# Will this change to a Trainium2 kernel pass its check?

The kernel runs 3 model parts in a row (unet, mamba780, pythia1b) on the 8 cores of one Trainium2 chip. It is written with Tile and Bass and kept as a source tree under src/, which a build step joins into one file. The check builds it, runs it in the instruction-level simulator with the race detector on, and compares the outputs with a reference. The source before the change passes.

## The change

~~~diff
--- a/src/mamba/config.py
+++ b/src/mamba/config.py
@@ -1,6 +1,7 @@
 POS, CH, INNER = 384, 1536, 3072
 TILES = POS // 128
 IN = CH // 128
+OWN = 10
 HEADS, HEAD = 6, 64
 MINE = HEADS * HEAD
 VAL = MINE // 128
--- a/src/mamba/decay.py
+++ b/src/mamba/decay.py
@@ -1,7 +1,7 @@
 from concourse import mybir
 from src.common.pe import group
 from src.common.pe import turn as turn_tiles
-from src.mamba.config import IN, POS, SEG
+from src.mamba.config import OWN, POS, SEG
 ALU = mybir.AluOpType
 ACT = mybir.ActivationFunctionType
 DT, COL, ROW = 2, 3, 2
@@ -9,7 +9,7 @@
 def project(k, s):
     a, T = k.arena, k.nc.tensor
     for i in range(3):
-        ins = group(T, a.bank[DT][:, 6 * i : 6 * i + 6], ((a["ma.h"][:, c, 128 * i : 128 * i + 128], a["ma.wdt"][:, c, :]) for c in range(IN)))
+        ins = group(T, a.bank[DT][:, 6 * i : 6 * i + 6], ((a["ma.h"][:, c, 128 * i : 128 * i + 128], a["ma.wdt"][:, c, :]) for c in range(OWN)))
     return s.pe.up(ins)
 def steps(k, s, projected):
     nc, a = k.nc, k.arena
--- a/src/mamba/prep.py
+++ b/src/mamba/prep.py
@@ -1,7 +1,7 @@
 from concourse import mybir
 from src.common.norm import rsqrt
 from src.common.warm import busy
-from src.mamba.config import CH, EPS, POS
+from src.mamba.config import CH, EPS, OWN, POS
 from src.mamba.plan import G_A
 ALU = mybir.AluOpType
 ACT = mybir.ActivationFunctionType
@@ -33,15 +33,13 @@
         busy(k, s, 14)
         s.pe.hold(A, turned)
         s.pe.hold(V, turned)
-        for b in (0, 1, 2, 3, 4):
-            for c in (2 * b, 2 * b + 1):
-                src = a.half(b)[:, 384 * (c % 2) : 384 * (c % 2) + POS]
-                for t in (c, c + 10) if c < 2 else (c,):
-                    gain = col[:, G_A + t : G_A + t + 1]
-                    if b in (0, 2, 3):
-                        s.dve.up(V.tensor_scalar(out=h[:, t, :], in0=src, scalar1=gain, scalar2=None, op0=ALU.mult))
-                    else:
-                        s.act.up(A.activation(out=h[:, t, :], in_=src, func=ACT.Copy, scale=gain))
+        s.dve.up(V.tensor_copy(out=h[:, 0:2, :], in_=a.half(0)[:, 0 : 2 * POS].rearrange("p (c t) -> p c t", t=POS)))
+        for c in range(2, OWN):
+            src, gain = a.half(c // 2)[:, 384 * (c % 2) : 384 * (c % 2) + POS], col[:, G_A + c : G_A + c + 1]
+            if c // 2 in (2, 3):
+                s.dve.up(V.tensor_scalar(out=h[:, c, :], in0=src, scalar1=gain, scalar2=None, op0=ALU.mult))
+            else:
+                s.act.up(A.activation(out=h[:, c, :], in_=src, func=ACT.Copy, scale=gain))
         s.act.done(h, *a.bank[0:5])
         s.dve.done(h, *a.bank[0:5])
         squares(2)
--- a/src/mamba/project.py
+++ b/src/mamba/project.py
@@ -2,7 +2,7 @@
 from src.common.pe import group
 from src.common.tables import EXP, SILU, SOFTPLUS, preload
 from src.mamba import decay, mix, plan, prep
-from src.mamba.config import GET, IN, POS, PUT, TAPS, VAL
+from src.mamba.config import GET, OWN, POS, PUT, TAPS, VAL
 ALU = mybir.AluOpType
 ACT = mybir.ActivationFunctionType
 PROJ = (0, 1)
@@ -18,7 +18,7 @@
             bank = a.bank[PROJ[n % 2]]
             if n >= 2:
                 s.dve.hold(T, freed[n - 2])
-            banks.append((bank[:, 0:POS], s.pe.up(group(T, bank[:, 0:POS], ((w[:, c, at : at + 128], h[:, c, :]) for c in range(IN))))))
+            banks.append((bank[:, 0:POS], s.pe.up(group(T, bank[:, 0:POS], ((w[:, c, at : at + 128], h[:, c, :]) for c in range(OWN))))))
         def scale(out):
             bank, n = banks[len(freed)]
             s.pe.hold(V, n)
--- a/src/mamba/setup.py
+++ b/src/mamba/setup.py
@@ -1,7 +1,8 @@
 from concourse import mybir
 from src.common import columns
-from src.mamba.config import TAPS, VAL
-from src.mamba.plan import ROWS, tap
+from src.mamba.config import OWN, TAPS, VAL
+from src.mamba.plan import G_A, ROWS, tap
+ALU = mybir.AluOpType
 ACT = mybir.ActivationFunctionType
 def vectors(k, bank):
     nc, a = k.nc, k.arena
@@ -24,6 +25,19 @@
         s.pe.owns(head, a["ones"], a.bank[bank])
         s.dve.owns(per, skip, na, a.bank[bank])
         s.act.owns(per, na)
+def fold(k):
+    a, V, col = k.arena, k.nc.vector, k.arena["ma.col"]
+    weights = [a["ma." + n] for n in ("wdt", "wu", "wz")]
+    gain = lambda t: col[:, G_A + t : G_A + t + 1]
+    with k.sections.open("ma.fold") as s:
+        for w in weights:
+            for t in (0, 1):
+                s.dve.up(V.tensor_scalar(out=w[:, t, :], in0=w[:, t, :], scalar1=gain(t), scalar2=None, op0=ALU.mult))
+        s.dve.chain(V)
+        for w in weights:
+            for t in (0, 1):
+                s.dve.up(V.scalar_tensor_tensor(out=w[:, t, :], in0=w[:, OWN + t, :], scalar=gain(OWN + t), in1=w[:, t, :], op0=ALU.mult, op1=ALU.add))
+        s.dve.owns(*weights, col)
 def blank(k):
     a, P = k.arena, k.nc.gpsimd
     with k.sections.open("ma.blank") as s:
--- a/src/pythia/finish.py
+++ b/src/pythia/finish.py
@@ -6,24 +6,22 @@
 HALF = IN // 2 * B
 def run(k):
     nc, a = k.nc, k.arena
-    T, A, V, ident, y, rows, every = nc.tensor, nc.scalar, nc.vector, a["ident"], a["py.y"], a["py.rowsout"], a["py.all"]
+    T, A, V, ident, y, rows = nc.tensor, nc.scalar, nc.vector, a["ident"], a["py.y"], a["py.rowsout"]
     flat = lambda t: t[:, :, :].rearrange("p n b -> p (n b)")
-    shares = [flat(a["py.part"])] + [every[:, r, :] for r in range(1, 8)]
     with k.sections.open("py.finish") as s:
-        ready = []
         for h in (0, 1):
-            cols = slice(HALF * h, HALF * h + HALF)
-            s.pe.hold(V, s.pe.up(group(T, a.bank[SUM[h]][:, 0:HALF], ((ident[:, :], share[:, cols]) for share in shares))))
-            ready.append(s.dve.up(V.tensor_tensor(out=flat(y)[:, cols], in0=a.bank[SUM[h]][:, 0:HALF], in1=flat(a["py.xb"])[:, cols], op=ALU.add)))
-        for h in (0, 1):
+            cols, every = slice(HALF * h, HALF * h + HALF), a[f"py.all{h}"]
+            shares = [a[f"py.part{h}"][:, :]] + [every[:, r, :] for r in range(1, 8)]
+            s.pe.hold(V, s.pe.up(group(T, a.bank[SUM[h]][:, 0:HALF], ((ident[:, :], share) for share in shares))))
+            s.dve.hold(T, s.dve.up(V.tensor_tensor(out=flat(y)[:, cols], in0=a.bank[SUM[h]][:, 0:HALF], in1=flat(a["py.xb"])[:, cols], op=ALU.add)))
             half = a.half(TURN[h])
-            s.dve.hold(T, ready[h])
             done = s.pe.up(turn(T, half, (y[:, 8 * h + n, :] for n in range(8)), ident[:, :]))
             e, line = (V, s.dve) if h else (A, s.act)
             s.pe.hold(e, done)
             line.up((V.tensor_copy if h else A.copy)(out=rows[:, 1024 * h : 1024 * h + 1024], in_=half[0:B, :]))
             line.done(rows)
-        s.pe.owns(ident, every, a["py.part"])
+            s.pe.owns(every, a[f"py.part{h}"])
+        s.pe.owns(ident)
         s.act.owns(a.bank[TURN[0]])
         s.dve.owns(a["py.xb"], y, a.bank[TURN[1]], *(a.bank[b] for b in SUM))
         s.pe.owns(y, *(a.bank[b] for b in SUM + TURN))
--- a/src/pythia/layer.py
+++ b/src/pythia/layer.py
@@ -9,8 +9,10 @@
 def outputs(k):
     mlp.outputs(k)
 def last(k):
-    every, part = k.arena["py.all"], k.arena["py.part"]
-    return every[:, :, :], part[:, :, :].rearrange("p n b -> p (n b)"), lambda r: every[:, r, :]
+    def part(h):
+        every = k.arena[f"py.all{h}"]
+        return every[:, :, :], k.arena[f"py.part{h}"][:, :], lambda r: every[:, r, :]
+    return [part(h) for h in (0, 1)]
 def store(k, outs):
     finish.run(k)
     k.nc.scalar.dma_start(out=outs[2][:, :], in_=k.arena["py.rowsout"][:, :])
--- a/src/pythia/mlp.py
+++ b/src/pythia/mlp.py
@@ -4,7 +4,7 @@
 from src.pythia.plan import at
 ALU = mybir.AluOpType
 ACT = mybir.ActivationFunctionType
-HID, OUT = 5, 6
+HID, OUT = 5, (6, 7)
 PARTS = ((0, 3), (3, 8), (8, 8))
 def hidden(k, s, part):
     nc, a = k.nc, k.arena
@@ -27,21 +27,24 @@
         s.act.owns(pre)
 def outputs(k):
     nc, a = k.nc, k.arena
-    T, A, mix, hid, wo, wd, part = nc.tensor, nc.scalar, a["py.mix"], a["py.hid"], a["py.wo"], [a[f"py.wdown{i}"] for i in range(3)], a["py.part"]
-    bank = a.bank[OUT]
+    T, A, mix, hid, wo, wd = nc.tensor, nc.scalar, a["py.mix"], a["py.hid"], a["py.wo"], [a[f"py.wdown{i}"] for i in range(3)]
     with k.sections.open("py.outputs") as s:
-        for n in range(IN):
-            for t in range(UP):
-                piece = max(i for i in range(3) if DOWN[i] <= t)
-                w = wd[piece][:, t - DOWN[piece], 128 * n : 128 * n + 128]
-                T.matmul(bank[:, B * n : B * n + B], lhsT=w, rhs=hid[:, t, :], start=n == t == 0, stop=False, skip_group_check=True)
-        for n in range(IN):
-            for t in range(PART):
-                last = n == IN - 1 and t == PART - 1
-                ins = T.matmul(bank[:, B * n : B * n + B], lhsT=wo[:, t, 128 * n : 128 * n + 128], rhs=mix[:, t, :], start=False, stop=last, skip_group_check=True)
-        s.pe.hold(A, s.pe.up(ins))
-        s.act.up(A.copy(out=part[:, :, :].rearrange("p n b -> p (n b)"), in_=bank[:, 0 : IN * B]))
-        s.act.done(part)
-        s.pe.owns(mix, hid, wo, *wd, bank)
-        s.act.owns(bank)
+        for h in (0, 1):
+            bank, part, tiles = a.bank[OUT[h]], a[f"py.part{h}"], range(IN // 2)
+            cols = lambda n: slice(128 * (IN // 2 * h + n), 128 * (IN // 2 * h + n) + 128)
+            for n in tiles:
+                for t in range(UP):
+                    piece = max(i for i in range(3) if DOWN[i] <= t)
+                    w = wd[piece][:, t - DOWN[piece], cols(n)]
+                    T.matmul(bank[:, B * n : B * n + B], lhsT=w, rhs=hid[:, t, :], start=n == t == 0, stop=False, skip_group_check=True)
+            for n in tiles:
+                for t in range(PART):
+                    last = n == IN // 2 - 1 and t == PART - 1
+                    ins = T.matmul(bank[:, B * n : B * n + B], lhsT=wo[:, t, cols(n)], rhs=mix[:, t, :], start=False, stop=last, skip_group_check=True)
+            s.pe.hold(A, s.pe.up(ins))
+            s.act.up(A.copy(out=part[:, :], in_=bank[:, 0 : IN // 2 * B]))
+            s.act.done(part)
+            s.act.owns(bank)
+            s.pe.owns(bank)
+        s.pe.owns(mix, hid, wo, *wd)
 
--- a/src/pythia/plan.py
+++ b/src/pythia/plan.py
@@ -26,8 +26,8 @@
         ("py.ha", [128, IN, B], BF16), ("py.hm", [128, IN, B], BF16), ("py.q", small, BF16), ("py.k", small, BF16), ("py.vn", small, F32), ("py.kq", small, F32),
         ("py.sT", [128, B], F32), ("py.nm", [B, 1], F32), ("py.tot", [B, 1], F32), ("py.e", [B, PAST + 1], F32), ("py.p", [B, PAST + 1], BF16),
         ("py.pT", [128, B], BF16), ("py.dg", [B, B], BF16), ("py.t", small, F32), ("py.mix", small, BF16), ("py.pre", [128, UP, B], F32), ("py.hid", [128, UP, B], BF16),
-        ("py.xb", [128, IN, B], F32), ("py.part", [128, IN, B], BF16), ("py.y", [128, IN, B], BF16),
+        ("py.xb", [128, IN, B], F32), *((f"py.part{h}", [128, IN // 2 * B], BF16) for h in (0, 1)), ("py.y", [128, IN, B], BF16),
     )
-    a.pack("u", 43136, ("py.all", [128, 8, IN * B], BF16))
+    a.pack("u", 43136, *((f"py.all{h}", [128, 8, IN // 2 * B], BF16) for h in (0, 1)))
     a.pack("kv", 0, ("py.rowsout", [B, 2048], BF16))
 
--- a/src/pythia/setup.py
+++ b/src/pythia/setup.py
@@ -6,8 +6,9 @@
 KEYS = (5, 6, 7)
 def receive(k):
     with k.sections.open("py.receive") as s:
-        s.pool.up(k.nc.gpsimd.memset(k.arena["py.all"][:, :, :], 0.0))
-        s.pool.owns(k.arena["py.all"])
+        for every in (k.arena["py.all0"], k.arena["py.all1"]):
+            s.pool.up(k.nc.gpsimd.memset(every[:, :, :], 0.0))
+            s.pool.owns(every)
 def blank(k):
     with k.sections.open("py.blank") as s:
         turn = k.arena["py.turn"]
--- a/src/schedule.py
+++ b/src/schedule.py
@@ -57,6 +57,7 @@
     unet.attention(k)
     unet.finish(k)
     mamba_setup.vectors(k, 5)
+    mamba_setup.fold(k)
     pythia_setup.turn_keys(k, 1)
     pythia_setup.vectors(k, 3)
     warm(k, "warm5", 4)
@@ -80,7 +81,7 @@
     pythia.project(k)
     pythia.attention(k, lambda s: mamba.finish_rows(k, s))
     pythia.outputs(k)
-    collect(tc, unet.last(k), pythia.last(k), *mamba.last(k))
+    collect(tc, unet.last(k), *pythia.last(k), *mamba.last(k))
     warm(k, "warm6", 18)
     unet.store_last(k, outs)
     mamba.store(k, outs)
~~~

## Review

The diff splits py.all and py.part in halves, adds mamba fold over ma.wdt, ma.wu, ma.wz, and skips tiles 10 and 11 of ma.h. Which lines of src/ place, read or write these tiles, and which define collect, OUT banks and G_A?

~~~text
$ grep -rnE 'py\.(all|part|wdown|rowsout)|ma\.(wdt|wu|wz|h|col)"|G_A|def collect|"ma\.|def pack|OWN' src
src/mamba/mix.py:9:    T, V, uc, vd, dt, half = nc.tensor, nc.vector, a["ma.uc"], a["ma.vd"], a["ma.dt"], a.half(TURN[m % 2])
src/mamba/mix.py:22:    vd, fade = a["ma.vd"], a["ma.fade"]
src/mamba/mix.py:33:    uc, sg, y, y2, yg, col = (a["ma." + n] for n in ("uc", "sg", "y", "y2", "yg", "col"))
src/mamba/mix.py:35:    s.dve.up(V.scalar_tensor_tensor(out=y2[:, m, :], in0=uc[:, m, :], scalar=a["ma.skip"][:, m : m + 1], in1=a.bank[SUM[m]][:, 0:POS], op0=ALU.mult, op1=ALU.add))
src/mamba/tail.py:15:    T, V, y2, yg, wo, ones, pay = nc.tensor, nc.vector, a["ma.y2"], a["ma.yg"], a["ma.wo"], a["ones"], a["ma.pay"]
src/mamba/tail.py:17:    with k.sections.open("ma.partial") as s:
src/mamba/tail.py:32:    T, V, pays, tot, xp, res = nc.tensor, nc.vector, a["ma.pays"], a["ma.tot"], a["xp"], a["ma.res"]
src/mamba/tail.py:34:    with k.sections.open("ma.finish") as s:
src/mamba/tail.py:45:        mid = a["ma.mid"]
src/mamba/layer.py:15:    gather(k.tc, [(a["ma.pays"][:, :, :].bitcast(words), a["ma.pay"][:, :].bitcast(words), "R p n -> S p R n", None)])
src/mamba/layer.py:20:    scatter(k.tc, a["ma.parts"][:, :, :], a["ma.part"][:, :, :, :].rearrange("p s i c -> p (s i c)"), "R p (S x) -> S p R x", stream=ROWS)
src/mamba/layer.py:26:        rows = a[f"ma.y1.{i}"]
src/mamba/layer.py:27:        return rows[:, :], a[f"ma.y1s{i}"][:, :], lambda r: rows[:, GROUP * r : GROUP * r + GROUP]
src/mamba/layer.py:34:            q.dma_start(out=rows(i, slice(0, GROUP)), in_=a[f"ma.y1s{i}"][:, :])
src/mamba/layer.py:36:            q.dma_start(out=rows(i, slice(GROUP, CH)), in_=a[f"ma.y1.{i}"][:, GROUP:CH])
src/mamba/decay.py:12:        ins = group(T, a.bank[DT][:, 6 * i : 6 * i + 6], ((a["ma.h"][:, c, 128 * i : 128 * i + 128], a["ma.wdt"][:, c, :]) for c in range(IN)))
src/mamba/decay.py:16:    V, dt, dta = nc.vector, a["ma.dt"], a["ma.dta"]
src/mamba/decay.py:20:        s.dve.up(V.scalar_tensor_tensor(out=dt[:, i, :], in0=bank[:, 6 * i : 6 * i + 6], scalar=a["ma.rs"][:, i : i + 1], in1=a["ma.per"][:, 12:18], op0=ALU.mult, op1=ALU.add))
src/mamba/decay.py:23:    rate, d3 = a["ma.na"][:, :].unsqueeze(1).to_broadcast([128, 3, 6]), a["ma.d3"]
src/mamba/decay.py:35:    T, V, d3, upto, nrun, col = nc.tensor, nc.vector, a["ma.d3"], a["upto"], a["ma.nrun"], a.bank[COL]
src/mamba/decay.py:44:    T, V, R3, row = nc.tensor, nc.vector, a["ma.R3"], a.bank[ROW]
src/mamba/decay.py:46:    n = s.pe.up(turn_tiles(T, row, (a["ma.nrun"][:, i, :] for i in range(3)), a["eye"][:, :]))
src/mamba/decay.py:47:    rest, lo, minus = a["ma.run"], a["ma.lo"], row[0:6, 0:POS]
src/mamba/decay.py:61:    T, A, R3, sel = nc.tensor, nc.scalar, a["ma.R3"], a["sel"]
src/mamba/decay.py:76:        n = s.act.up(A.activation(out=a["ma.fade"][:, h, SEG[i] : SEG[i + 1]], in_=src, func=ACT.Exp, bias=a["ma.nrun"][:, i, h : h + 1], scale=1.0))
src/mamba/project.py:12:    T, A, V, col = nc.tensor, nc.scalar, nc.vector, a["ma.col"]
src/mamba/project.py:13:    h, wu, wz, R, x, acc, uc, sg, link, fade, diag, up = (a["ma." + n] for n in ("h", "wu", "wz", "R", "x", "acc", "uc", "sg", "link", "fade", "diag", "up"))
src/mamba/project.py:14:    with k.sections.open("ma.project") as s:
src/mamba/project.py:124:        s.pe.owns(diag, up, a["ma.wdt"], a["ones"], a["ones32"], a["upto"], a["eye"], a["sel"], a["mask"], a["ident"])
src/mamba/project.py:126:        s.dve.owns(a["ma.na"], a["ma.per"], a["ma.rs"], a["ma.skip"], a["eye"], R, x, link, col)
src/mamba/project.py:128:        s.all_own(acc, uc, sg, fade, *(a["ma." + n] for n in ("dt", "dta", "d3", "dg", "nrun", "R3", "run", "lo", "vd", "y", "y2", "yg")), *a.bank)
src/mamba/setup.py:8:    columns.turn(k, "ma.columns", a["ma.rows"], ROWS, a["ma.col"], bank)
src/mamba/setup.py:10:    per, na, skip, head = a["ma.per"], a["ma.na"], a["ma.skip"], a["ma.head"]
src/mamba/setup.py:11:    with k.sections.open("ma.heads") as s:
src/mamba/setup.py:29:    with k.sections.open("ma.blank") as s:
src/mamba/setup.py:30:        R3, up, diag, col = a["ma.R3"], a["ma.up"], a["ma.diag"], a["ma.col"]
src/mamba/rows.py:10:    T, A, V, yg, wo, part = nc.tensor, nc.scalar, nc.vector, a["ma.yg"], a["ma.wo"], a["ma.part"]
src/mamba/rows.py:29:    V, tot, parts, half, total = nc.vector, a["ma.tot"], a["ma.parts"], a["ma.half"], a["ma.total"]
src/mamba/rows.py:40:            out=a[f"ma.y1s{i}"][:, :], in0=total[:, GROUP * i : GROUP * i + GROUP], scalar=tot[:, 24 + i : 25 + i], in1=y0[:, bass.ds(pid * GROUP, GROUP)], op0=ALU.mult, op1=ALU.add))
src/mamba/rows.py:41:        s.dve.done(a[f"ma.y1s{i}"])
(97 lines in all)
~~~

The list was cut at 40 of 97 lines and did not show collect, OUT banks, or where G_A is defined; it did show project.py owning col at line 126. What are the order, DMA placement and section sequence in schedule.py around the new fold?

~~~text
$ cat -n src/schedule.py | sed -n '1,80p'
1	from src.common import consts
2	from src.common.exchange import collect
3	from src.common.kit import Kit
4	from src.common.warm import busy, warm
5	from src.mamba import layer as mamba
6	from src.mamba import load as mamba_load
7	from src.mamba import plan as mamba_plan
8	from src.mamba import setup as mamba_setup
9	from src.pythia import layer as pythia
10	from src.pythia import load as pythia_load
11	from src.pythia import plan as pythia_plan
12	from src.pythia import setup as pythia_setup
13	from src.unet import layer as unet
14	from src.unet import load as unet_load
15	from src.unet import plan as unet_plan
16	from src.unet import setup as unet_setup
17	def place(a):
18	    unet_plan.place(a)
19	    mamba_plan.weights(a)
20	    mamba_plan.place(a)
21	    pythia_plan.weights(a)
22	    pythia_plan.place(a)
23	def run(tc, ins, outs):
24	    k = Kit(tc)
25	    a, behind = k.arena, k.stream.behind
26	    place(a)
27	    unet_load.first(k, ins)
28	    consts.build(k)
29	    unet_setup.pads(k)
30	    pythia_setup.blank(k)
31	    unet_load.vectors(k, ins)
32	    consts.scan(k)
33	    consts.select(k)
34	    unet.enter(k)
35	    behind(a["un.ab0"])
36	    unet_load.conv(k, ins, "un.w2", "unet_w_c2")
37	    pythia_load.keys(k, ins, 0)
38	    unet_load.columns(k, ins)
39	    warm(k, "warm1", 10)
40	    unet.conv1(k)
41	    pythia_setup.turn_keys(k, 0)
42	    behind(a["un.ab1"])
43	    unet_load.attention(k, ins)
44	    unet_load.output(k, ins)
45	    mamba_load.vectors(k, ins)
46	    pythia_load.vectors(k, ins)
47	    unet_setup.columns(k)
48	    warm(k, "warm2", 14, 4)
49	    unet.conv2(k)
50	    unet_setup.cut(k)
51	    warm(k, "warm3", 30, 4)
52	    behind(a["un.ab0"])
53	    mamba_load.steps(k, ins)
54	    mamba_load.inputs(k, ins)
55	    mamba_load.outputs(k, ins)
56	    pythia_load.keys(k, ins, 1)
57	    unet.attention(k)
58	    unet.finish(k)
59	    mamba_setup.vectors(k, 5)
60	    pythia_setup.turn_keys(k, 1)
61	    pythia_setup.vectors(k, 3)
62	    warm(k, "warm5", 4)
63	    behind(a["un.y0s2"])
64	    pythia_load.attention(k, ins, ("w_q", "w_k", "w_v"))
65	    pythia_load.up(k, ins)
66	    pythia_load.cache(k, ins)
67	    mamba.enter(k)
68	    mamba.body(k)
69	    pythia_load.down(k, ins, 0)
70	    mamba.share(k)
71	    pythia_setup.receive(k)
72	    behind(a["ma.pay"])
73	    pythia_load.attention(k, ins, ("w_o",))
74	    pythia_load.down(k, ins, 1)
75	    pythia_load.down(k, ins, 2)
76	    mamba.exchange_rows(k)
77	    tc.no_sync_barrier()
78	    unet.store(k, outs)
79	    pythia.enter(k, lambda s, part: busy(k, s, (3, 8)[part]))
80	    pythia.project(k)
~~~

Which memory regions does mamba/plan.py give to the weights, ma.col and ma.h, and what is the column order at G_A?

~~~text
$ cat -n src/mamba/plan.py | sed -n '1,80p'
1	from src.common.arena import BF16, F32
2	from src.mamba.config import IN, MINE, POS, VAL
3	ROWS = 35
4	G_A, G_O, TAP = 0, 12, 15
5	def tap(m, j):
6	    return TAP + 3 * j + m if m < VAL else TAP + 12 + 2 * j + m - VAL
7	def weights(a):
8	    a.pack("w1", 0, ("ma.wu", [128, IN, MINE + 256], BF16), ("ma.wz", [128, IN, MINE], BF16), ("ma.h", [128, IN, POS], BF16))
9	    a.pack("w2", 0, ("ma.wdt", [128, IN, 6], BF16), ("ma.wo", [128, VAL, 1536], BF16))
10	    a.pack(
11	        "vec", 2560,
12	        ("ma.rows", [ROWS, 128], BF16), ("ma.col", [128, ROWS], F32), ("ma.head", [1, 18], BF16), ("ma.per", [128, 18], F32), ("ma.skip", [128, 3], F32), ("ma.na", [128, 6], F32),
13	    )
14	def place(a):
15	    at = a.pack("u", 32768, ("ma.junk", [128, 1280], BF16), ("ma.dg", [128, 3, 128], F32), ("ma.R", [128, POS], F32), ("ma.x", [128, 2, POS], F32))
16	    at = a.pack("u", at, ("ma.acc", [128, VAL, POS], F32), ("ma.diag", [128, 8, 128], BF16), ("ma.up", [128, 2, POS + 4], BF16))
17	    at = a.pack("u", at, ("ma.uc", [128, VAL + 2, POS], BF16), ("ma.sg", [128, VAL, POS], BF16), ("ma.vd", [128, 3, MINE], BF16), ("ma.link", [128, 768], BF16))
18	    at = a.pack("u", at, ("ma.fade", [128, 6, 768], BF16), ("ma.y", [128, VAL, POS], BF16), ("ma.y2", [128, VAL, POS], BF16), ("ma.yg", [128, VAL, POS], BF16))
19	    a.pack(
20	        "u", at,
21	        ("ma.R3", [96, POS], BF16), ("ma.run", [6, POS], F32), ("ma.lo", [6, POS], BF16), ("ma.dtb", [128, 6], F32),
22	        ("ma.ss", [128, 3, 3], F32), ("ma.rs", [128, 3], F32), ("ma.dt", [128, 3, 6], F32), ("ma.dta", [128, 3, 6], F32), ("ma.d3", [128, 3, 18], BF16), ("ma.nrun", [128, 3, 6], F32),
23	        ("ma.res", [128, 12, 24], BF16), ("ma.mid", [128, 12, 24], F32), ("ma.tot", [128, 27], F32), ("xp", [128, 16, 24], BF16),
24	        ("ma.pay", [128, 342], BF16), ("ma.pays", [128, 8, 342], BF16),
25	    )
26	    a.pack("u", 32768, ("ma.part", [128, 8, 3, 192], BF16), *((f"ma.y1s{i}", [128, 192], BF16) for i in range(3)))
27	    a.pack("u", 32768, ("ma.half", [128, 4, 576], BF16), ("ma.total", [128, 576], F32))
28	    a.pack("w2", 0, ("ma.parts", [128, 8, 576], BF16))
29	    a.pack("u", 32768 + 2560 + 1536 + 1536 + 3072 + 4608 + 2048 + 1568, *((f"ma.y1.{i}", [128, 1536], BF16) for i in range(3)))
~~~

In schedule.py fold would stand after mamba_setup.vectors at line 59. In mamba/plan.py, ma.wu, ma.wz and ma.h share region w1; G_A is 0 with 12 columns. The import of F32 and BF16 points to src/common/arena.py: how does pack place tiles, and does it pad or bound offsets?

~~~text
$ cat -n src/common/arena.py | sed -n '1,70p'
1	from concourse import mybir
2	BF16 = mybir.dt.bfloat16
3	F32 = mybir.dt.float32
4	SIZE = {BF16: 2, F32: 4}
5	ZONES = {}
6	_cursor = 0
7	for _name, _bytes in (
8	    ("const", 6656),
9	    ("vec", 4608),
10	    ("keep", 12544),
11	    ("w1", 33792),
12	    ("w2", 9376),
13	    ("w3", 32768),
14	    ("kv", 24576),
15	    ("u", 88448),
16	):
17	    ZONES[_name] = (_cursor, _bytes)
18	    _cursor += _bytes
19	TOTAL = _cursor
20	BANKS = 8
21	def bytes_of(shape, dtype):
22	    n = SIZE[dtype]
23	    for d in shape[1:]:
24	        n *= d
25	    return (n + 31) // 32 * 32
26	class Arena:
27	    def __init__(self, nc):
28	        self.nc, self.t = nc, {}
29	        nc.alloc_sbuf_tensor("arena", [128, TOTAL], mybir.dt.uint8)
30	        self.base = nc.sbuf_base - TOTAL
31	        self.bank = [nc.alloc_psum_tensor(f"bank{i}", [128, 512], F32) for i in range(BANKS)]
32	    def pack(self, zone, start, *rows):
33	        first, room = ZONES[zone]
34	        for name, shape, dtype in rows:
35	            assert name not in self.t, name
36	            self.t[name] = self.nc.alloc_sbuf_tensor_at(name.replace(".", "_"), list(shape), dtype, offset=self.base + first + start)
37	            start += bytes_of(shape, dtype)
38	            assert start <= room, f"{name} ends at {start} of {room} bytes in zone {zone}"
39	        return start
40	    def __getitem__(self, name):
41	        return self.t[name]
42	    def half(self, i):
43	        return self.bank[i][:, :].bitcast(BF16)
~~~

What does the producer of ma.h in prep.py do with banks, gains, reads of ma.col and squares, so that the unscaled copy of tiles 0 and 1 can be judged?

~~~text
$ cat -n src/mamba/prep.py | sed -n '1,70p'
1	from concourse import mybir
2	from src.common.norm import rsqrt
3	from src.common.warm import busy
4	from src.mamba.config import CH, EPS, POS
5	from src.mamba.plan import G_A
6	ALU = mybir.AluOpType
7	ACT = mybir.ActivationFunctionType
8	RES, SCALE = 5, 6
9	CUT = 768
10	def run(k):
11	    nc, a = k.nc, k.arena
12	    T, A, V = nc.tensor, nc.scalar, nc.vector
13	    y0, h, ss, rs, junk, col, res, ident = [a[f"y0.{i}"] for i in range(3)], *(a["ma." + n] for n in ("h", "ss", "rs", "junk", "col", "res")), a["ident"]
14	    with k.sections.open("ma.prep") as s:
15	        def squares(i):
16	            s.act.chain(A)
17	            s.act.up(A.activation(out=junk[:, 0:CUT], in_=y0[i][:, 0:CUT], func=ACT.Square, accum_out=ss[:, i, 0:1]))
18	            s.act.chain(A)
19	            s.act.up(A.activation(out=junk[:, 0:256], in_=y0[i][:, 0:256], func=ACT.Square, accum_out=ss[:, i, 1:2]))
20	            x = y0[i][:, CUT:1280]
21	            s.dve.chain(V)
22	            s.dve.up(V.scalar_tensor_tensor(out=junk[:, CUT:1280], in0=x, scalar=1.0, in1=x, op0=ALU.mult, op1=ALU.mult, accum_out=ss[:, i, 2:3]))
23	        for i in range(3):
24	            for c in range(10):
25	                at = 384 * (c % 2) + 128 * i
26	                ins = T.transpose(out=a.half(c // 2)[:, at : at + 128], in_=y0[i][:, 128 * c : 128 * c + 128], identity=ident[:, :])
27	            turned = s.pe.up(ins)
28	            if i < 2:
29	                squares(i)
30	        for c in range(10):
31	            ins = T.transpose(out=a.half(RES)[:, 32 * c : 32 * c + 32], in_=y0[2][96:128, 128 * c : 128 * c + 128], identity=ident[96:128, 96:128])
32	        kept = s.pe.up(ins)
33	        busy(k, s, 14)
34	        s.pe.hold(A, turned)
35	        s.pe.hold(V, turned)
36	        for b in (0, 1, 2, 3, 4):
37	            for c in (2 * b, 2 * b + 1):
38	                src = a.half(b)[:, 384 * (c % 2) : 384 * (c % 2) + POS]
39	                for t in (c, c + 10) if c < 2 else (c,):
40	                    gain = col[:, G_A + t : G_A + t + 1]
41	                    if b in (0, 2, 3):
42	                        s.dve.up(V.tensor_scalar(out=h[:, t, :], in0=src, scalar1=gain, scalar2=None, op0=ALU.mult))
43	                    else:
44	                        s.act.up(A.activation(out=h[:, t, :], in_=src, func=ACT.Copy, scale=gain))
45	        s.act.done(h, *a.bank[0:5])
46	        s.dve.done(h, *a.bank[0:5])
47	        squares(2)
48	        s.act.hold(V)
49	        s.dve.chain(V)
50	        s.dve.up(V.tensor_reduce(out=rs[:, :], in_=ss[:, :, :], axis=mybir.AxisListType.X, op=ALU.add))
51	        s.dve.hold(nc.gpsimd)
52	        rsqrt(k, s, rs[:, :], rs[:, :], EPS, 1.0 / CH)
53	        s.pool.done(rs)
54	        s.pe.hold(V, kept)
55	        tail = a.half(RES)[:, 0:320].rearrange("p (c t) -> p c t", t=32)
56	        s.dve.up(V.tensor_copy(out=res[:, 0:10, :], in_=tail[:, :, 8:32]))
57	        s.dve.up(V.tensor_copy(out=res[:, 10:12, :], in_=tail[:, 0:2, 8:32]))
58	        s.dve.owns(res, junk, ss)
59	        for c in (s.pe, s.act, s.dve):
60	            c.owns(*y0)
61	        s.pe.owns(*a.bank[0:6])
62	        s.dve.owns(a.bank[RES])
63	        s.pe.owns(ident)
64	        s.act.owns(col, junk, ss)
65	        s.dve.owns(col)
66	def scale(k, s):
67	    nc, a = k.nc, k.arena
68	    V, T, dg, rs = nc.vector, nc.tensor, a["ma.dg"], a["ma.rs"]
69	    for i in range(3):
70	        n = s.dve.up(V.tensor_scalar(out=dg[:, i, :], in0=a["eye"][:, :], scalar1=rs[:, i : i + 1], scalar2=None, op0=ALU.mult))
~~~

How does project.py consume ma.wu, ma.wz and ma.h?

~~~text
$ cat -n src/mamba/project.py | sed -n '1,80p'
1	from concourse import mybir
2	from src.common.pe import group
3	from src.common.tables import EXP, SILU, SOFTPLUS, preload
4	from src.mamba import decay, mix, plan, prep
5	from src.mamba.config import GET, IN, POS, PUT, TAPS, VAL
6	ALU = mybir.AluOpType
7	ACT = mybir.ActivationFunctionType
8	PROJ = (0, 1)
9	SLOT = {PUT: 1, GET: 2, 0: 0}
10	def run(k):
11	    nc, a = k.nc, k.arena
12	    T, A, V, col = nc.tensor, nc.scalar, nc.vector, a["ma.col"]
13	    h, wu, wz, R, x, acc, uc, sg, link, fade, diag, up = (a["ma." + n] for n in ("h", "wu", "wz", "R", "x", "acc", "uc", "sg", "link", "fade", "diag", "up"))
14	    with k.sections.open("ma.project") as s:
15	        banks, freed, mixed, soft, spent = [], [], {}, {}, []
16	        def matmuls(w, at):
17	            n = len(banks)
18	            bank = a.bank[PROJ[n % 2]]
19	            if n >= 2:
20	                s.dve.hold(T, freed[n - 2])
21	            banks.append((bank[:, 0:POS], s.pe.up(group(T, bank[:, 0:POS], ((w[:, c, at : at + 128], h[:, c, :]) for c in range(IN))))))
22	        def scale(out):
23	            bank, n = banks[len(freed)]
24	            s.pe.hold(V, n)
25	            freed.append(s.dve.up(V.tensor_tensor(out=out, in0=bank, in1=R[:, :], op=ALU.mult)))
26	        def convolve(m, scaled=False):
27	            u, out, tap = x[:, len(mixed) % 2, :], acc[:, SLOT[m], :], lambda j: col[:, plan.tap(m, j) : plan.tap(m, j) + 1]
28	            if not scaled:
29	                s.dve.hold(V, list(mixed.values())[-2])
30	                scale(u)
31	            s.dve.hold(V, freed[len(mixed)])
32	            s.dve.up(V.tensor_scalar(out=out, in0=u, scalar1=tap(3), scalar2=None, op0=ALU.mult))
33	            for back in (1, 2, 3):
34	                s.dve.chain(V)
35	                mixed[m] = s.dve.up(V.scalar_tensor_tensor(out=out[:, back:], in0=u[:, 0 : POS - back], scalar=tap(3 - back), in1=out[:, back:], op0=ALU.mult, op1=ALU.add))
36	        def convolve_pe(m, bank):
37	            s.dve.hold(T, freed[2 + m])
38	            at = TAPS * (m - 1)
39	            turned[m] = bank[:, 0:POS], s.pe.up(group(T, bank[:, 0:POS], ((diag[:, at + j, :], up[:, m - 1, j : j + POS]) for j in range(TAPS))))
40	        def soften(m):
41	            if m in turned:
42	                src, n = turned[m]
43	                s.pe.hold(A, n)
44	            else:
45	                src = acc[:, SLOT[m], :]
46	                s.dve.hold(A, mixed[m])
47	            soft[m] = s.act.up(A.activation(out=uc[:, m, :], in_=src, func=ACT.Silu))
48	        def gates(m):
49	            s.dve.hold(A, zs[m])
50	            gated[m] = s.act.up(A.activation(out=sg[:, m, :], in_=sg[:, m, :], func=ACT.Silu))
51	        def links():
52	            s.act.hold(T, soft[GET])
53	            b0, b1 = a.bank[4], a.bank[5]
54	            s.act.hold(T, spent[-1])
55	            for i, out in enumerate((b0[:, 0:POS], b1[:, 0:256], b1[:, 256:384])):
56	                ins = T.matmul(out, lhsT=uc[:, PUT, 128 * i : 128 * i + 128], rhs=uc[:, GET, 128 * i : POS], start=True, stop=True)
57	            s.pe.hold(A, s.pe.up(ins))
58	            s.act.up(A.copy(out=link[:, 0:384], in_=b0[:, 0:384]))
59	            s.act.up(A.copy(out=link[:, 384:768], in_=b1[:, 0:384]))
60	            return s.act.n
61	        def fades(m):
62	            for head in (2 * m, 2 * m + 1):
63	                faded[head] = s.dve.up(V.tensor_tensor(out=fade[:, head, :], in0=fade[:, head, :], in1=link[:, :], op=ALU.mult))
64	        def spread(m):
65	            for head in (2 * m, 2 * m + 1):
66	                decay.spread(k, s, head, ready, spent)
67	        gated, faded, zs, turned = {}, {}, [], {}
68	        preload(k, SOFTPLUS)
69	        projected = decay.project(k, s)
70	        matmuls(wu, 128 * PUT)
71	        keep = prep.scale(k, s)
72	        ready = decay.steps(k, s, projected)
73	        preload(k, EXP)
74	        split = decay.turn(k, s, decay.sums(k, s, ready))
75	        matmuls(wu, 128 * GET)
76	        keep()
77	        scale(x[:, 0, :])
78	        ready = split()
79	        convolve(PUT, True)
80	        scale(x[:, 1, :])
~~~

Which offsets and dimensions in pythia/plan.py bound py.part, py.all and the tiles behind them?

~~~text
$ cat -n src/pythia/plan.py | sed -n '1,40p'
1	from src.common.arena import BF16, F32
2	from src.pythia.config import B, DOWN, HEAD, IN, PART, PAST, UP
3	VECTORS = (("g_a", IN), ("b_a", IN), ("g_m", IN), ("b_m", IN), ("b_o", IN), ("b_down", IN), ("b_up", UP), ("b_q", PART), ("b_k", PART), ("b_v", PART))
4	ROWS = sum(n for _, n in VECTORS)
5	def at(name):
6	    first = 0
7	    for n, rows in VECTORS:
8	        if n == name:
9	            return first, first + rows
10	        first += rows
11	def weights(a):
12	    a.pack("w3", 0, *((f"py.{n}", [128, IN, HEAD], BF16) for n in ("wq", "wk", "wv")), ("py.wo", [128, PART, 2048], BF16))
13	    a.pack("kv", 0, ("py.keys", [128, PART, B, PAST], BF16), ("py.v", [128, B, HEAD], BF16))
14	    a.pack("w3", 0, *((f"py.raw{i}", [128, B // 2, HEAD], BF16) for i in (0, 1)))
15	    a.pack("u", 0, ("py.wup", [128, IN, 1024], BF16))
16	    a.pack("w1", 0, *((f"py.wdown{i}", [128, DOWN[i + 1] - DOWN[i], 2048], BF16) for i in range(3)))
17	    a.pack(
18	        "vec", 3200,
19	        ("py.rows", [ROWS, 128], BF16), ("py.col", [128, ROWS], F32), ("py.turn", [128, 2], BF16), ("py.bq", [128, PART], F32),
20	    )
21	def place(a):
22	    small = [128, PART, B]
23	    a.pack(
24	        "u", 59456,
25	        ("py.x2", [128, 12, B], BF16), ("py.mean", [128, B], F32), ("py.var", [128, B], F32), ("py.c", [128, IN, B], F32), ("py.cm", [128, IN, B], F32),
26	        ("py.ha", [128, IN, B], BF16), ("py.hm", [128, IN, B], BF16), ("py.q", small, BF16), ("py.k", small, BF16), ("py.vn", small, F32), ("py.kq", small, F32),
27	        ("py.sT", [128, B], F32), ("py.nm", [B, 1], F32), ("py.tot", [B, 1], F32), ("py.e", [B, PAST + 1], F32), ("py.p", [B, PAST + 1], BF16),
28	        ("py.pT", [128, B], BF16), ("py.dg", [B, B], BF16), ("py.t", small, F32), ("py.mix", small, BF16), ("py.pre", [128, UP, B], F32), ("py.hid", [128, UP, B], BF16),
29	        ("py.xb", [128, IN, B], F32), ("py.part", [128, IN, B], BF16), ("py.y", [128, IN, B], BF16),
30	    )
31	    a.pack("u", 43136, ("py.all", [128, 8, IN * B], BF16))
32	    a.pack("kv", 0, ("py.rowsout", [B, 2048], BF16))
~~~

arena.py lines 42-43 make half(i) a bf16 view of bank i, 1024 columns, so a 768-column copy fits; B is not yet printed. Open: collect's semaphores, bank overlap in finish, fold against its loads, cross-section order. Which banks are SUM and TURN in finish.py?

~~~text
$ cat -n src/pythia/finish.py | sed -n '1,30p'
1	from concourse import mybir
2	from src.common.pe import group, turn
3	from src.pythia.config import B, IN
4	ALU = mybir.AluOpType
5	SUM, TURN = (0, 3), (1, 2)
6	HALF = IN // 2 * B
7	def run(k):
8	    nc, a = k.nc, k.arena
9	    T, A, V, ident, y, rows, every = nc.tensor, nc.scalar, nc.vector, a["ident"], a["py.y"], a["py.rowsout"], a["py.all"]
10	    flat = lambda t: t[:, :, :].rearrange("p n b -> p (n b)")
11	    shares = [flat(a["py.part"])] + [every[:, r, :] for r in range(1, 8)]
12	    with k.sections.open("py.finish") as s:
13	        ready = []
14	        for h in (0, 1):
15	            cols = slice(HALF * h, HALF * h + HALF)
16	            s.pe.hold(V, s.pe.up(group(T, a.bank[SUM[h]][:, 0:HALF], ((ident[:, :], share[:, cols]) for share in shares))))
17	            ready.append(s.dve.up(V.tensor_tensor(out=flat(y)[:, cols], in0=a.bank[SUM[h]][:, 0:HALF], in1=flat(a["py.xb"])[:, cols], op=ALU.add)))
18	        for h in (0, 1):
19	            half = a.half(TURN[h])
20	            s.dve.hold(T, ready[h])
21	            done = s.pe.up(turn(T, half, (y[:, 8 * h + n, :] for n in range(8)), ident[:, :]))
22	            e, line = (V, s.dve) if h else (A, s.act)
23	            s.pe.hold(e, done)
24	            line.up((V.tensor_copy if h else A.copy)(out=rows[:, 1024 * h : 1024 * h + 1024], in_=half[0:B, :]))
25	            line.done(rows)
26	        s.pe.owns(ident, every, a["py.part"])
27	        s.act.owns(a.bank[TURN[0]])
28	        s.dve.owns(a["py.xb"], y, a.bank[TURN[1]], *(a.bank[b] for b in SUM))
29	        s.pe.owns(y, *(a.bank[b] for b in SUM + TURN))
~~~

schedule.py line 2 names the file of collect. How does collect in src/common/exchange.py count transfers and semaphores per part?

~~~text
$ cat -n src/common/exchange.py | sed -n '1,80p'
1	from concourse import mybir
2	from concourse.replica_groups import get_cc_xor_peer_info
3	CORES = 8
4	GROUPS = [list(range(8))]
5	ARRIVALS = 16
6	def gather(tc, *parts, stream=None, many=False):
7	    sends = [send for part in parts for send in part]
8	    with tc.collective(replica_groups=GROUPS, shared_outs=[send[0] for send in sends], sems=len(parts) + many, stream=stream) as cc:
9	        own = cc.sems[-1] if many else None
10	        counts = [
11	            sum(cc.remote_dma_broadcast_einops(dst, src, remote_sem=sem, repeat=pattern, sizes=sizes, local_sem=own) for dst, src, pattern, sizes in part)
12	            for sem, part in zip(cc.sems, parts)
13	        ]
14	        for sem, n, part in zip(cc.sems, counts, parts):
15	            assert n == ARRIVALS * len(part)
16	            cc.wait_inc(sem, n, acquire=[send[0] for send in part])
17	        if many:
18	            cc.wait_inc(own, len(sends) * tc.nc.gpsimd.remote_dma_broadcast_local_sem_inc, acquire_for_writing=[send[1] for send in sends], block_collective=True)
19	def scatter(tc, dst, src, pattern, stream=None):
20	    with tc.collective(replica_groups=GROUPS, shared_outs=[dst], sems=1, stream=stream) as cc:
21	        n = cc.remote_dma_broadcast_einops(dst, src, remote_sem=cc.sems[0], rearrange=pattern)
22	        cc.wait_inc(cc.sems[0], n, acquire=[dst])
23	def collect(tc, *parts):
24	    with tc.collective(replica_groups=GROUPS, shared_outs=[p[0] for p in parts], sems=len(parts), stream="to core 0", alternate_barrier_sems=True) as cc:
25	        for arm in tc.SwitchCoreId([mybir.EngineType.Pool], n=128):
26	            rank = arm.logical % CORES
27	            if not rank:
28	                cc.wait_entry_barrier(synchronizes=[])
29	            for sem, (buffer, source, place) in zip(cc.sems, parts):
30	                if rank:
31	                    to = get_cc_xor_peer_info(arm.logical, rank)
32	                    cc.remote_dma(place(rank), source, remote_sem=sem, pid=to.peer_pid, routing_id=to.peer_routing_id, dma_engine_mask=to.peer_dma_mask)
33	                else:
34	                    arrivals = sum(get_cc_xor_peer_info(arm.logical, r).peer_dma_mask.bit_count() for r in range(1, CORES))
35	                    cc.wait_inc(sem, arrivals, acquire=[buffer])
~~~

Where in src/ are the section methods owns, done, hold, chain and up defined, and which lines carry the w1 loads, behind and the stream that order the fold against its weights?

~~~text
$ grep -rnE 'def (owns|done|hold|chain|up|all_own|open|behind|load|steps|inputs|outputs|collect|warm|busy|_)|^B, |^B = |\bB = |class |"ma\.(wdt|wu|wz)|(SUM|TURN|OUT|HID) ?[,=]' src
src/mamba/mix.py:6:TURN, SUM = (2, 3), (6, 7, 2)
src/mamba/tail.py:8:PART, SUM = 3, 4
src/mamba/decay.py:12:        ins = group(T, a.bank[DT][:, 6 * i : 6 * i + 6], ((a["ma.h"][:, c, 128 * i : 128 * i + 128], a["ma.wdt"][:, c, :]) for c in range(IN)))
src/mamba/decay.py:14:def steps(k, s, projected):
src/mamba/project.py:124:        s.pe.owns(diag, up, a["ma.wdt"], a["ones"], a["ones32"], a["upto"], a["eye"], a["sel"], a["mask"], a["ident"])
src/mamba/plan.py:8:    a.pack("w1", 0, ("ma.wu", [128, IN, MINE + 256], BF16), ("ma.wz", [128, IN, MINE], BF16), ("ma.h", [128, IN, POS], BF16))
src/mamba/plan.py:9:    a.pack("w2", 0, ("ma.wdt", [128, IN, 6], BF16), ("ma.wo", [128, VAL, 1536], BF16))
src/mamba/load.py:19:def steps(k, ins):
src/mamba/load.py:20:    w = k.arena["ma.wdt"]
src/mamba/load.py:21:    k.stream.load("ma.wdt", [(w, w[:, :, :], wide(ins, "w_dt"))])
src/mamba/load.py:22:def inputs(k, ins):
src/mamba/load.py:24:    u, w = a["ma.wu"], wide(ins, "w_u")
src/mamba/load.py:25:    st.group("ma.wu", [(u, u[:, :, MINE:], w[:, :, 3072:3328]), (u, u[:, :, 0:MINE], w[:, :, bass.ds(k.pid * MINE, MINE)])])
src/mamba/load.py:26:    st.load("ma.wz", [(a["ma.wz"], a["ma.wz"][:, :, :], wide(ins, "w_z"))])
src/mamba/load.py:27:def outputs(k, ins):
src/pythia/config.py:1:B, CH, PAST = 24, 2048, 128
src/pythia/layer.py:9:def outputs(k):
src/pythia/mlp.py:7:HID, OUT = 5, 6
src/pythia/mlp.py:28:def outputs(k):
src/pythia/finish.py:5:SUM, TURN = (0, 3), (1, 2)
src/pythia/attend.py:7:SCORE, LINE, TURN, NEW, MIX = 0, 1, 2, 3, 4
src/pythia/attend.py:13:    score, line, turned, new, out = (a.bank[b] for b in (SCORE, LINE, TURN, NEW, MIX))
src/pythia/load.py:22:def up(k, ins):
src/common/warm.py:1:def warm(k, name, count, bank=7):
src/common/warm.py:4:def busy(k, s, count, bank=7):
src/common/kit.py:5:class Kit:
src/common/kit.py:6:    def __init__(self, tc):
src/common/arena.py:26:class Arena:
src/common/arena.py:27:    def __init__(self, nc):
src/common/arena.py:40:    def __getitem__(self, name):
src/common/stream.py:3:class Stream:
src/common/stream.py:4:    def __init__(self, tc):
src/common/stream.py:7:    def behind(self, tensor):
src/common/stream.py:9:    def _begin(self):
src/common/stream.py:14:    def load(self, name, rows, queue=None):
src/common/order.py:6:class Count:
src/common/order.py:7:    def __init__(self, tc, name):
src/common/order.py:9:    def up(self, ins, by=1):
src/common/order.py:13:    def hold(self, engine, n=None):
src/common/order.py:17:    def owns(self, *tensors):
(60 lines in all)
~~~

SUM is (0, 3), TURN is (1, 2), disjoint; B is 24, so each py.all half takes 3072 bytes, each py.part half 384. collect takes one semaphore per part. The Count class is in src/common/order.py; what do owns, done and chain guarantee across sections?

~~~text
$ cat -n src/common/order.py | sed -n '1,80p'
1	from contextlib import contextmanager
2	SETS = 6
3	LINES = ("pe", "act", "dve", "pool", "aux")
4	def views(tensors):
5	    return [t[:] for t in {t.name: t for t in tensors}.values()]
6	class Count:
7	    def __init__(self, tc, name):
8	        self.sem, self.n, self.tensors, self.early = tc.alloc_semaphore(name), 0, [], {}
9	    def up(self, ins, by=1):
10	        ins.then_inc(self.sem, by)
11	        self.n += by
12	        return self.n
13	    def hold(self, engine, n=None):
14	        n = self.n if n is None else n
15	        if n > 0:
16	            engine.wait_ge(self.sem, n)
17	    def owns(self, *tensors):
18	        self.tensors += tensors
19	    def done(self, *tensors):
20	        self.early.setdefault(self.n, []).extend(tensors)
21	    def chain(self, engine):
22	        self.hold(engine)
23	class Section:
24	    def __init__(self, counts):
25	        for c in counts:
26	            c.n, c.tensors, c.early = 0, [], {}
27	        self.pe, self.act, self.dve, self.pool, self.aux = counts
28	        self.rows, self.values, self.sums = [], [], []
29	    def all_own(self, *tensors):
30	        for c in (self.pe, self.act, self.dve, self.pool, self.aux):
31	            if c.n:
32	                c.owns(*tensors)
33	class Sections:
34	    def __init__(self, tc):
35	        self.tc, self.turn = tc, 0
36	        self.sets = [[Count(tc, f"{line}{i}") for line in LINES] for i in range(SETS)]
37	    @contextmanager
38	    def open(self, name):
39	        counts = self.sets[self.turn % SETS]
40	        self.turn += 1
41	        done, s, nc = {}, Section(counts), self.tc.nc
42	        with self.tc.tile_critical(name=name, done=done):
43	            yield s
44	            for c, engine in zip(counts, (nc.tensor, nc.scalar, nc.vector, nc.gpsimd)):
45	                if c.n in c.early and c.tensors:
46	                    c.hold(engine)
47	                    c.up(engine.nop())
48	            for c in counts:
49	                for n, tensors in sorted({**c.early, **({c.n: c.early.get(c.n, []) + c.tensors} if c.n else {})}.items()):
50	                    done[(c.sem, n)] = views(tensors)
~~~

fold writes ma.wdt, ma.wu and ma.wz, whose loads go through the stream. What does src/common/stream.py line 7 onwards make a load wait for, and how does it hand the tensors on to the fold?

~~~text
$ cat -n src/common/stream.py | sed -n '1,60p'
1	from src.common.order import views
2	RING = 8
3	class Stream:
4	    def __init__(self, tc):
5	        self.tc, self.nc, self.turn, self.gate = tc, tc.nc, 0, None
6	        self.ring = [tc.alloc_semaphore(f"load{i}") for i in range(RING)]
7	    def behind(self, tensor):
8	        self.gate = tensor
9	    def _begin(self):
10	        if self.gate is not None:
11	            self.nc.sync.clobber_nop([self.nc.sync.lower_ap(self.gate[:])])
12	        self.gate = None
13	        return self.nc.sync
14	    def load(self, name, rows, queue=None):
15	        for tensor, view, src in rows:
16	            sem = self.ring[self.turn % RING]
17	            self.turn += 1
18	            done = {(sem, 16): [tensor[:]] + ([self.gate[:]] if queue is None and self.gate is not None else [])}
19	            with self.tc.tile_critical(name=f"{name}{self.turn}", done=done):
20	                (queue or self._begin()).dma_start(out=view, in_=src).then_inc(sem, 16)
21	    def group(self, name, rows, queue=None):
22	        sem = self.ring[self.turn % RING]
23	        self.turn += 1
24	        tensors = [r[0] for r in rows] + ([self.gate] if queue is None and self.gate is not None else [])
25	        with self.tc.tile_critical(name=name, done={(sem, 16 * len(rows)): views(tensors)}):
26	            q = queue or self._begin()
27	            for _, view, src in rows:
28	                q.dma_start(out=view, in_=src).then_inc(sem, 16)
~~~

order.py lines 37-50 hand owned or done tiles to Tile at a count; stream.py lines 18-25 hand a load's tensor at its DMA count. Still unread: Tile's use of those counts, semaphore limits, tolerance, the former holders of w1. Which outcome does the check give?

## Verdict

1. The change folds gains of tiles 0, 1, 10 and 11 into ma.wdt, ma.wu and ma.wz, sums ten tiles, and splits the py.part and py.all exchange in halves.
2. Values: prep.py lines 37-44 gave tiles c and c+10 the same source, so x*(g0*w0+g10*w10) is algebraically equal. Extra bf16 rounding of the weights is likely tolerated; the limit was not read.
3. Copy of tiles 0 and 1: arena.py lines 42-43 give 1024 bf16 columns per bank; prep.py line 25 fills columns 0 to 767, and T signals at line 27 before the hold on V.
4. Fold: the loads at schedule.py lines 53-54 precede it; stream.py lines 18 and 25 publish each weight at its DMA count. The chain orders both passes, and owns publishes the weights at the last count (order.py lines 48-50). Tile's handling of this and the w1 holders before it stay open, likely sound.
5. Placement: B is 24, so two halves of 3072 bytes equal the old 6144; two parts of 384 equal the old 768.
6. Finish: SUM (0, 3) and TURN (1, 2) are disjoint; each PE wait names an addition already issued, so no cycle appears.
7. Outputs: each bank has its own start and stop. Bank 7 is also the warm default; the change owns it on PE and ACT.
8. The heaviest open risk is collect's added semaphore and the shifted section sets. exchange.py lines 24-35 count arrivals per part, each on its own semaphore, so this likely holds.

Forecast: passes.

## The check

~~~text
tile_stack_unet_mamba780_pythia1b.py: 45 modules, 1930 lines
Relative error of output 0 in the simulator: 3.826e-03
Relative error of output 1 in the simulator: 5.840e-03
Relative error of output 2 in the simulator: 7.343e-03
1 passed
~~~

## What the pass rests on

The check passed with errors 3.826e-03, 5.840e-03 and 7.343e-03, so the fold stays within tolerance. Its second pass reads w tiles 0 and 1 that the first pass writes on the same engine. Does the race detector object when the chain between the passes is taken away?

In ma.fold the first six vector instructions write tiles 0 and 1 of ma.wdt, ma.wu and ma.wz, and the next six read those tiles as in1 and write them again. The s.dve.chain(V) between them makes the vector engine wait until its own count has reached six. Without it, issue order on the engine is what remains, and no wait shows that the first writes have landed before the later reads.

~~~diff
--- a/src/mamba/setup.py
+++ b/src/mamba/setup.py
@@ -33,7 +33,6 @@
         for w in weights:
             for t in (0, 1):
                 s.dve.up(V.tensor_scalar(out=w[:, t, :], in0=w[:, t, :], scalar1=gain(t), scalar2=None, op0=ALU.mult))
-        s.dve.chain(V)
         for w in weights:
             for t in (0, 1):
                 s.dve.up(V.scalar_tensor_tensor(out=w[:, t, :], in0=w[:, OWN + t, :], scalar=gain(OWN + t), in1=w[:, t, :], op0=ALU.mult, op1=ALU.add))
~~~

Data race: the race detector should likely stop the run in ma.fold with a RaceCondition between two vector instructions on ma.wdt, ma.wu or ma.wz, the later one reading what the earlier one wrote.

~~~text
tile_stack_unet_mamba780_pythia1b.py: 45 modules, 1929 lines
E   concourse.bass_interp.WorkerRaceCondition: Worker process crashed during simulation: 1 (exit code 1), 2 (exit code 1), 3 (exit code 1), 4 (exit code 1), 5 (exit code 1), 6 (exit code 1), 7 (exit code 1), 8 (exit code 1)
E   Worker 1 raised bass_rust.RaceCondition: Single-core race (core 0)
E   READ(timed_kernel/ma_wdt_207) without proper synchronization with prior op WRITE(timed_kernel/ma_wdt_207) which is DVE instruction #174, but this READ is only synchronized with DVE instructions through #166.
E   Prior Instruction I-1851 : DVE TensorScalarPtr wait:S[collective_4_88]>=176 out=[dt.bfloat16@timed_kernel/ma_wdt_207_set:[[72, 128], [1, 6]]] in=[dt.bfloat16@timed_kernel/ma_wdt_207_set:[[72, 128], [1, 6]], dt.float32@timed_kernel/ma_col_210_set:[[35, 128], [1, 1]]] op0=AluOpType.mult reverse0=False op1=AluOpType.bypass reverse1=False apply_transpose=False is_tensor_scalar_addr=False is_scalar_tensor_tensor=False is_tensor_tensor_scan=False negate_second_output=False  update:S[dve0]++1 layer=timed_kernel
E   Current Instruction I-1857 : DVE TensorScalarPtr out=[dt.bfloat16@timed_kernel/ma_wdt_207_set:[[72, 128], [1, 6]]] in=[dt.bfloat16@timed_kernel/ma_wdt_207_set+60:[[72, 128], [1, 6]], dt.float32@timed_kernel/ma_col_210_set+10:[[35, 128], [1, 1]], dt.bfloat16@timed_kernel/ma_wdt_207_set:[[72, 128], [1, 6]]] op0=AluOpType.mult reverse0=False op1=AluOpType.add reverse1=False apply_transpose=False is_tensor_scalar_addr=False is_scalar_tensor_tensor=True is_tensor_tensor_scan=False negate_second_output=False  update:S[dve0]++1 layer=timed_kernel
E   Prior WRITE AP: PhysicalAccessPattern(ap=[[72, 128], [1, 6]], offset=0, dtype=dt.bfloat16, dynamic_ap_info=None, memref='timed_kernel/ma_wdt_207', memsetref='timed_kernel/ma_wdt_207_set', shape_register=None, bass_ap=None)
E   Current READ AP: PhysicalAccessPattern(ap=[[72, 128], [1, 6]], offset=0, dtype=dt.bfloat16, dynamic_ap_info=None, memref='timed_kernel/ma_wdt_207', memsetref='timed_kernel/ma_wdt_207_set', shape_register=None, bass_ap=None)
E   Shadow view of prior WRITE:1081
E   Shadow view of current READ:1081
E   Prior Instruction Traceback:
E     File "test_sim_stack_unet_mamba780_pythia1b.py", line 1161, in test_tile_stack_unet_mamba780_pythia1b
E       _rtest()
E     File "test_sim_stack_unet_mamba780_pythia1b.py", line 867, in test_tile_stack_unet_mamba780_pythia1b
E       _ret = tile_stack_unet_mamba780_pythia1b_kernel(tc, ins, outs)
E     File "src/main.py:16, in tile_stack_unet_mamba780_pythia1b_kernel
E       schedule__run(tc, ins, outs)
E     File "src/schedule.py:60, in schedule__run
E       mamba_setup__fold(k)
E     File "src/mamba/setup.py:35, in mamba_setup__fold
E       s.dve.up(V.tensor_scalar(out=w[:, t, :], in0=w[:, t, :], scalar1=gain(t), scalar2=None, op0=mamba_setup__ALU.mult))
E   Current Instruction Traceback:
E     File "test_sim_stack_unet_mamba780_pythia1b.py", line 1161, in test_tile_stack_unet_mamba780_pythia1b
E       _rtest()
E     File "test_sim_stack_unet_mamba780_pythia1b.py", line 867, in test_tile_stack_unet_mamba780_pythia1b
E       _ret = tile_stack_unet_mamba780_pythia1b_kernel(tc, ins, outs)
E     File "src/main.py:16, in tile_stack_unet_mamba780_pythia1b_kernel
E       schedule__run(tc, ins, outs)
E     File "src/schedule.py:60, in schedule__run
E       mamba_setup__fold(k)
E     File "src/mamba/setup.py:38, in mamba_setup__fold
E       s.dve.up(V.scalar_tensor_tensor(out=w[:, t, :], in0=w[:, mamba_config__OWN + t, :], scalar=gain(mamba_config__OWN + t), in1=w[:, t, :], op0=mamba_setup__ALU.mult, op1=mamba_setup__ALU.add))
E   caused by RuntimeError: in instruction I-1857: OpDebugInfo(OpDebugInfoData { op_name: None, tensorizer_id: None, filename: Some("tile_stack_unet_mamba780_pythia1b.py"), lineno: Some(760), bass_funcname: Some("mamba_setup__fold"), kernel_name: Some("test_tile_stack_unet_mamba780_pythia1b:timed_kernel"), 
E   (The other workers' errors are in this exception's `raised`, and on stderr.)
1 failed
~~~

## Why

In src/mamba/setup.py, fold scales tiles 0 and 1 of ma.wdt, ma.wu and ma.wz, then reads them again to add tiles 10 and 11. Between the two passes s.dve.chain(V) makes DVE wait for the section's own DVE count. With it the changed kernel passed; with only that line removed, worker 1 raised RaceCondition on ma.wdt: I-1857 reads what I-1851 (#174) wrote, but is synchronized with DVE instructions only through #166. The runs do not isolate the split of py.part and py.all, the one added semaphore in collect, or the hand-over of the weights to ma.project. In these runs, a DVE read of weights that an earlier DVE instruction had written failed with issue order alone between them, and held with a wait on the DVE count there.

Read before the verdict: src/schedule.py:1-80, src/mamba/plan.py:1-80, src/common/arena.py:1-70, src/mamba/prep.py:1-70, src/mamba/project.py:1-80, src/pythia/plan.py:1-40, src/pythia/finish.py:1-30, src/common/exchange.py:1-80, src/common/order.py:1-80, src/common/stream.py:1-60.
